# Will this change to a Trainium2 kernel pass its check?

The kernel runs 3 model parts in a row (tinystar, lstm, stablelm) on the 8 cores of one Trainium2 chip. It is written with Tile and Bass and kept as a source tree under src/, which a build step joins into one file. The check builds it, runs it in the instruction-level simulator with the race detector on, and compares the outputs with a reference. The source before the change passes.

## The change

~~~diff
--- a/src/common/order.py
+++ b/src/common/order.py
@@ -51,8 +51,9 @@
     def arrived(self, lane, tensor):
         for dma, n in self.arrivals.get(tensor.name, ()):
             lane.wait(dma, n)
-    def load(self, lane, out, in_, *tensors, engine=None):
-        n = lane.mark((engine or self.lanes.nc.sync).dma_start(out=out, in_=in_), 16)
+    def load(self, lane, out, in_, *tensors, engine=None, run=None):
+        cap = {"max_dma_last_dim": run} if run else {}
+        n = lane.mark((engine or self.lanes.nc.sync).dma_start(out=out, in_=in_, **cap), 16)
         if tensors:
             self.done(lane, *tensors)
         return n
--- a/src/common/stream.py
+++ b/src/common/stream.py
@@ -1,7 +1,7 @@
 RING = 10
 class Load:
-    def __init__(self, tensor, *copies):
-        self.tensor, self.copies, self.names = tensor, copies, [tensor.name]
+    def __init__(self, tensor, *copies, run=None):
+        self.tensor, self.copies, self.names, self.run = tensor, copies, [tensor.name], run
     def over(self, *tensors):
         self.names += [t.name for t in tensors]
         return self
@@ -36,7 +36,7 @@
             s.sp.wait(lane, lane.n)
             s.claim(s.sp, *load.names)
             for out, in_ in load.copies:
-                s.load(lane, out, in_)
+                s.load(lane, out, in_, run=load.run)
             s.hand(lane, load.tensor)
             s.arrivals.setdefault(load.tensor.name, []).append((lane, lane.n))
             self.sent += 1
--- a/src/duet.py
+++ b/src/duet.py
@@ -40,14 +40,14 @@
     def pieces(self):
         low, high = (0, 1), (2, 3)
         return (
-            (self.pump(1), self.second_drive, self.own_inputs(0), self.by_step(2), self.by_step(3), self.drive(1, low), self.turn(1)),
-            (self.pump(1), self.own_inputs(1), self.drive(1, high), self.turn(3)),
-            (self.pump(1), self.project(0), self.first_rows, self.by_step(4), self.by_step(5), self.drive(2, low), self.turn(2)),
-            (self.pump(1), self.own_inputs(2), self.drive(2, high), self.statistics, self.by_step(6), self.by_step(7), self.turn(3)),
-            (self.pump(1), self.own_inputs(3), self.turned, self.drive(3, low), self.turn(2)),
-            (self.pump(1), self.drive(3, high), self.qkv(0)),
-            (self.pump(1), self.qkv(1), self.project(1), self.turn(1)),
-            (self.pump(1), self.qkv(2), self.project(2)),
+            (self.pump(2), self.second_drive, self.own_inputs(0), self.by_step(2), self.by_step(3), self.drive(1, low), self.turn(1)),
+            (self.pump(2), self.own_inputs(1), self.drive(1, high), self.turn(1)),
+            (self.pump(2), self.project(0), self.first_rows, self.by_step(4), self.by_step(5), self.drive(2, low), self.turn(1)),
+            (self.pump(2), self.own_inputs(2), self.drive(2, high), self.statistics, self.by_step(6), self.by_step(7), self.turn(1)),
+            (self.pump(2), self.own_inputs(3), self.turned, self.drive(3, low), self.turn(1)),
+            (self.pump(2), self.drive(3, high), self.qkv(0)),
+            (self.pump(2), self.qkv(1), self.project(1)),
+            (self.pump(2), self.qkv(2), self.project(2)),
         )
     def sends(self):
         ls, sl, gather = self.ls, self.sl, self.exchange.gather
--- a/src/schedule.py
+++ b/src/schedule.py
@@ -25,7 +25,7 @@
     w_back, w_in, h0a, h0b, c0, *rest = lstm_load.loads(ins, c, ls)
     start = [c0.over(slots[6]), *rest, w_v.over(slots[6]), h0a.over(slots[0]), w_q.over(slots[0]), h0b.over(slots[1]), w_k.over(slots[1])]
     wkv, w_q1, w_o1 = second[:3]
-    return [*first, *keys[0], *keys[1], wkv, w_q1, w_o1, *second[3:9], w_back, w_in, *keys[2], *keys[3], *second[9:], *keys[4], *start,
+    return [*first, wkv, *keys[0], w_q1, w_o1, *second[3:9], w_back, w_in, *keys[1], *keys[2], *keys[3], *second[9:], *keys[4], *start,
             *(half for pair in keys[5:] for half in pair), *values, w_o]
 def run(tc, ins, outs):
     nc = tc.nc
--- a/src/stablelm/load.py
+++ b/src/stablelm/load.py
@@ -32,7 +32,7 @@
 def cache(tensors, src, parts=1):
     n = CHUNK // parts
     view = lambda b: src[b:b + n].rearrange("b h (hi lo) e -> (h hi) b (lo e)", lo=4)
-    return [Load(t, (t[:, k * n:(k + 1) * n, :], view(CHUNK * i + k * n))) for i, t in enumerate(tensors) for k in range(parts)]
+    return [Load(t, (t[:, k * n:(k + 1) * n, :], view(CHUNK * i + k * n)), run=512) for i, t in enumerate(tensors) for k in range(parts)]
 def weights(ins, p):
     view = lambda name: ins["stablelm_w_" + name].rearrange("(k p) n -> p k n", p=P)
     return [Load(t, (t[:], view(name))) for t, name in zip((*p.w, p.w_o), "qkvo")]
--- a/src/tinystar/attend.py
+++ b/src/tinystar/attend.py
@@ -1,7 +1,7 @@
 from src.common.order import Section
 from src.common.types import P, Act, Alu, Axis
 from src.tinystar.config import E, GROUPS, JT, PER, ROWS, upper
-PASS = (0, 2, 1, 3)
+PASS = (3, 1, 2, 0)
 class Attend:
     def __init__(self, s, arena, c, p, l):
         self.s, self.nc, self.arena, self.c, self.p, self.l = s, s.lanes.nc, arena, c, p, l
@@ -155,7 +155,7 @@
                     a.invert(g - 1)
                 if j == 3 and g:
                     a.divide(g - 1)
-                if j % 2 and g + 1 < GROUPS:
+                if j % 2 == 0 and g + 1 < GROUPS:
                     a.score(4 * (g + 1) + j // 2)
                     a.top(4 * (g + 1) + j // 2)
             if g + 1 < GROUPS:
--- a/src/tinystar/layers.py
+++ b/src/tinystar/layers.py
@@ -7,12 +7,12 @@
         exchange.gather(p.kvall[l][:], p.kv[:])
         if l == 0:
             start.later(lanes, arena, c, p, ins, gap, vectors)
-        attend.run(lanes, arena, c, p, l, stream, (7, 12)[l])
+        attend.run(lanes, arena, c, p, l, stream, (7, 14)[l])
         if l == 0:
             start.second_vectors(lanes, arena, c, p)
             lanes.nc.gpsimd.memset(p.qt[E:E + 1, :, :], 0.0)
             between()
         else:
             before_last()
-        ffn.run(lanes, arena, c, p, l, keys, stream, ((1, 8), (1, 12))[l])
+        ffn.run(lanes, arena, c, p, l, keys, stream, ((1, 6), (1, 12))[l])
 
--- a/src/tinystar/project.py
+++ b/src/tinystar/project.py
@@ -44,6 +44,7 @@
                 lane.mark(nc.vector.tensor_scalar(dst, src, SCALE, bias, Alu.mult, Alu.add))
             else:
                 lane.mark(nc.scalar.activation(dst, src, Act.Identity, bias=bias, scale=SCALE))
+            s.give(2 + n, lane)
             s.done(lane, arena.pairs[1 + n // 2])
     p.slots.free(s, w)
     s.done(s.pe, p.ht, *arena.pairs[1:])
@@ -59,6 +60,8 @@
         keys_values(s, arena, p, l, tiles)
         s.done(s.pe, p.xn, c.ident)
         queries(s, arena, p, l, p.slots.take(), tiles)
+        if l:
+            cached.turn(s, 1)
         s.done(s.dve, p.ht, p.rstd)
         s.done(s.act, p.ht)
 
~~~

## Review

No result is in hand yet; the diff alters load pumping, key turning, the attend order, the give calls in tinystar/project.py and DMA shapes. How do give, done, claim, hand, arrived and mark work in src/common/order.py?

~~~text
$ cat -n src/common/order.py | sed -n '1,66p'
1	class Lane:
2	    def __init__(self, engine, sem):
3	        self.engine, self.sem, self.n, self.seen = engine, sem, 0, {}
4	    def mark(self, inst, by=1):
5	        inst.then_inc(self.sem, by)
6	        self.n += by
7	        return self.n
8	    def wait(self, other, n):
9	        if n > self.seen.get(other, 0):
10	            self.engine.wait_ge(other.sem, n)
11	            self.seen[other] = n
12	    def wait_self(self):
13	        self.wait(self, self.n)
14	class Lanes:
15	    def __init__(self, tc):
16	        nc = tc.nc
17	        self.tc, self.nc = tc, nc
18	        self.pe = Lane(nc.tensor, tc.alloc_semaphore("lane_pe"))
19	        self.act = Lane(nc.scalar, tc.alloc_semaphore("lane_act"))
20	        self.dve = Lane(nc.vector, tc.alloc_semaphore("lane_dve"))
21	        self.pool = Lane(nc.gpsimd, tc.alloc_semaphore("lane_pool"))
22	        self.sp = Lane(nc.sync, None)
23	        self.dmas = []
24	    def dma(self, name):
25	        lane = Lane(None, self.tc.alloc_semaphore(name))
26	        self.dmas.append(lane)
27	        return lane
28	class Section:
29	    def __init__(self, lanes, name):
30	        self.lanes, self.name, self.keys, self.credits, self.arrivals = lanes, name, {}, {}, {}
31	        self.ends, self.hands = {}, []
32	        self.pe, self.act, self.dve, self.pool, self.sp = lanes.pe, lanes.act, lanes.dve, lanes.pool, lanes.sp
33	    def _all(self):
34	        return [self.pe, self.act, self.dve, self.pool, self.sp, *self.lanes.dmas]
35	    def __enter__(self):
36	        for lane in self._all():
37	            lane.n, lane.seen = 0, {}
38	        self.guard = self.lanes.tc.tile_critical(name=self.name, done=self.keys)
39	        self.guard.__enter__()
40	        return self
41	    def done(self, lane, *tensors):
42	        self.ends.setdefault(lane, {}).update((t.name, t) for t in tensors)
43	    def hand(self, lane, *tensors, skip=0):
44	        self.hands.append((lane, lane.n + skip, tensors))
45	    def give(self, what, lane, n=None):
46	        self.credits.setdefault(what, []).append((lane, lane.n if n is None else n))
47	    def claim(self, lane, *what):
48	        for one in what:
49	            for other, n in self.credits.pop(one, ()):
50	                lane.wait(other, n)
51	    def arrived(self, lane, tensor):
52	        for dma, n in self.arrivals.get(tensor.name, ()):
53	            lane.wait(dma, n)
54	    def load(self, lane, out, in_, *tensors, engine=None):
55	        n = lane.mark((engine or self.lanes.nc.sync).dma_start(out=out, in_=in_), 16)
56	        if tensors:
57	            self.done(lane, *tensors)
58	        return n
59	    def __exit__(self, *args):
60	        if args[0] is None:
61	            for lane, n, tensors in self.hands:
62	                self.keys.setdefault((lane.sem, min(n, lane.n)), []).extend(t[:] for t in tensors)
63	            for lane in self._all():
64	                if lane.n:
65	                    self.keys.setdefault((lane.sem, lane.n), []).extend(t[:] for t in self.ends.get(lane, {}).values())
66	        return self.guard.__exit__(*args)
~~~

The order file showed that claim pops credits and makes the lane wait. What does the loop around the added give(2 + n, lane) in src/tinystar/project.py do, and what gives are already present there?

~~~text
$ cat -n src/tinystar/project.py | sed -n '1,63p'
1	from src.common import norm
2	from src.common.order import Section
3	from src.common.types import P, Act, Alu
4	from src.tinystar.config import B_A, B_KV, B_Q, D, E, G_A, HALF, HEADS, KT, PER, ROWS, SCALE
5	def normed(s, arena, c, p, l, gain, bias):
6	    vec = p.vec[l]
7	    ready = norm.centre(s, p.xn[:, 0:HALF], p.x[0][:], p)
8	    ready = norm.centre(s, p.xn[:, HALF:D], p.x[1][:], p)
9	    tiles = []
10	    for h, lane in enumerate((s.dve, s.act)):
11	        ps = arena.bank16(6 + h)
12	        n = norm.turn(s, c, 6 + h, ps, [p.xn[:, k::KT] for k in range(3 * h, 3 * h + 3)], ready)
13	        lane.wait(s.pe, n)
14	        for i in range(3):
15	            k = 3 * h + i
16	            out = norm.scale(s, lane, p.ht[:, k, :], ps[:, i * P:(i + 1) * P], vec[:, gain + k:gain + k + 1], vec[:, bias + k:bias + k + 1])
17	            tiles.append((lane, out))
18	    return tiles
19	def chain(s, out, weights, p, tiles):
20	    for k in range(KT):
21	        s.pe.wait(*tiles[k])
22	        last = s.lanes.nc.tensor.matmul(out, lhsT=weights(k), rhs=p.ht[:, k, :], start=k == 0, stop=k == KT - 1)
23	    return s.pe.mark(last)
24	def keys_values(s, arena, p, l, tiles):
25	    out = arena.bank(0)[:, 0:P]
26	    n = chain(s, out, lambda k: p.wkv[l][:, k, :], p, tiles)
27	    s.dve.wait(s.pe, n)
28	    s.dve.mark(s.lanes.nc.vector.tensor_scalar(p.kv[:], out, p.vec[l][:, B_KV:B_KV + 1], None, Alu.add))
29	    s.hand(s.dve, p.kv)
30	    s.done(s.dve, arena.pairs[0])
31	    s.done(s.pe, p.wkv[l], arena.pairs[0])
32	def queries(s, arena, p, l, w, tiles):
33	    nc = s.lanes.nc
34	    for n in range(HEADS // 2):
35	        out = arena.bank(2 + n)[:, 0:P]
36	        s.claim(s.pe, 2 + n)
37	        ready = chain(s, out, lambda k: w[:, k, n * P:(n + 1) * P], p, tiles)
38	        for half, lane in enumerate((s.act, s.dve)):
39	            h, rows = 2 * n + half, slice(half * E, (half + 1) * E)
40	            dst = p.qt[0:E, h // PER, :].rearrange("p (m h i) -> p m h i", h=PER, i=ROWS)[:, :, h % PER, :]
41	            src, bias = out[rows].rearrange("p (m i) -> p m i", i=ROWS), p.vec[l][rows, B_Q + h:B_Q + h + 1]
42	            lane.wait(s.pe, ready)
43	            if half:
44	                lane.mark(nc.vector.tensor_scalar(dst, src, SCALE, bias, Alu.mult, Alu.add))
45	            else:
46	                lane.mark(nc.scalar.activation(dst, src, Act.Identity, bias=bias, scale=SCALE))
47	            s.done(lane, arena.pairs[1 + n // 2])
48	    p.slots.free(s, w)
49	    s.done(s.pe, p.ht, *arena.pairs[1:])
50	    s.done(s.dve, p.qt, p.vec[l])
51	    s.done(s.act, p.qt, p.vec[l])
52	def run(lanes, arena, c, p, l, cached):
53	    norm.power(lanes, c, p)
54	    with Section(lanes, f"project{l}") as s:
55	        if l:
56	            cached.turn(s, 3, (s.act,))
57	        tiles = normed(s, arena, c, p, l, G_A, B_A)
58	        s.done(s.dve, p.mv, p.xn, *p.x)
59	        keys_values(s, arena, p, l, tiles)
60	        s.done(s.pe, p.xn, c.ident)
61	        queries(s, arena, p, l, p.slots.take(), tiles)
62	        s.done(s.dve, p.ht, p.rstd)
63	        s.done(s.act, p.ht)
~~~

queries has a claim at line 36 and no give. The diff also changes PASS: who waits on and gives score banks in src/tinystar/attend.py, and where is PASS used?

~~~text
$ cat -n src/tinystar/attend.py | sed -n '1,80p'
1	from src.common.order import Section
2	from src.common.types import P, Act, Alu, Axis
3	from src.tinystar.config import E, GROUPS, JT, PER, ROWS, upper
4	PASS = (0, 2, 1, 3)
5	class Attend:
6	    def __init__(self, s, arena, c, p, l):
7	        self.s, self.nc, self.arena, self.c, self.p, self.l = s, s.lanes.nc, arena, c, p, l
8	        self.scored, self.topped, self.based, self.turned, self.weighed, self.mixed = ({} for _ in range(6))
9	        self.rowed, self.inverted, self.ended = {}, {}, {}
10	        self.order = [(g, m) for g in range(GROUPS) for m in PASS]
11	        self.chunks = []
12	    def keys(self):
13	        s, nc, p, kvall = self.s, self.nc, self.p, self.p.kvall[self.l]
14	        by_tile = lambda rows: kvall[rows].rearrange("p r (j i) -> p j r i", i=16)
15	        out = lambda t, rows, j: t[rows, j:j + 4, :].rearrange("p j (r i) -> p j r i", i=16)
16	        low, high = slice(0, E), slice(E, P)
17	        for t, rows in ((p.kt, low), (p.vrow, high)):
18	            for j in (0, 4):
19	                n = s.act.mark(nc.scalar.copy(out(t, rows, j), by_tile(rows)[:, j:j + 4]))
20	            if t is p.kt:
21	                self.keyed = n
22	        s.done(s.act, p.kt, p.vrow, kvall)
23	        s.pe.wait(s.act, n)
24	        ps = self.arena.bank16(7)
25	        for j in range(JT):
26	            last = nc.tensor.transpose(ps[:, j * E:(j + 1) * E], p.vrow[high, j, :], self.c.ident[high, high])
27	        n = s.pe.mark(last)
28	        s.act.wait(s.pe, n)
29	        self.valued = s.act.mark(nc.scalar.copy(p.vt[:], ps[:, 0:JT * E].rearrange("p (j e) -> p j e", e=E)))
30	    def score(self, n):
31	        s, nc, p, (g, m) = self.s, self.nc, self.p, self.order[n]
32	        if n >= 2:
33	            s.pe.wait(s.dve, self.topped[n - 2])
34	        lhs = p.qt[:, g, m * P:(m + 1) * P]
35	        keys = p.kvall[self.l][:].rearrange("p r (j i) -> p j r i", i=16)
36	        nj = 2 * m + 2
37	        for b in range(0, nj, 4):
38	            tiles, last = min(4, nj - b), b + 4 >= nj
39	            out = self.arena.bank(b // 4 if m > 1 else 2)
40	            nc.tensor.matmul(out[:, 0:tiles * P], lhsT=lhs, rhs=keys[:, b:b + tiles], start=True, stop=not last)
41	        self.scored[n] = s.pe.mark(nc.tensor.matmul(out[:, (tiles - 2) * P:tiles * P], lhsT=self.c.ident[:], rhs=p.mask[:], start=False, stop=True))
42	    def top(self, n):
43	        s, (g, m) = self.s, self.order[n]
44	        s.dve.wait(s.pe, self.scored[n])
45	        ps = self.arena.bank(0, 2) if m > 1 else self.arena.bank(2)
46	        col = self.p.top[:, 4 * g + m:4 * g + m + 1]
47	        self.topped[n] = s.dve.mark(self.nc.vector.reduce_max(col, ps[:, 0:(2 * m + 2) * P], axis=Axis.X, negate=True))
48	    def chunk(self):
49	        n = len(self.chunks)
50	        if n >= 2:
51	            self.s.pe.wait(*self.chunks[n - 2])
52	        return self.arena.bank(4 + n % 2)
53	    def base(self, g):
54	        s, nc, p = self.s, self.nc, self.p
55	        ps = self.chunk()[E:E + 1, :]
56	        s.pe.wait(s.dve, self.topped[4 * g + 3])
57	        for m in range(4):
58	            last = nc.tensor.matmul(ps[:, m * P:(m + 1) * P], lhsT=p.top[:, 4 * g + m:4 * g + m + 1], rhs=self.c.ident[:], start=m == 0,
59	                                    stop=m == 3, skip_group_check=True)
60	        n = s.pe.mark(last)
61	        s.dve.wait(s.pe, n)
62	        self.based[g] = s.dve.mark(nc.vector.tensor_copy(p.qt[E:E + 1, g, :], ps))
63	        self.chunks.append((s.dve, self.based[g]))
64	    def turn(self, g, j):
65	        s, nc, p = self.s, self.nc, self.p
66	        first = j // 2 * P
67	        ps = self.chunk()[:, 0:512 - first]
68	        s.pe.wait(s.act, self.keyed)
69	        s.pe.wait(s.dve, self.based[g])
70	        nc.tensor.matmul(ps, lhsT=p.kt[:, j, :], rhs=p.qt[:, g, first:], start=True, stop=False)
71	        mask = p.maskt[:, j % 2].rearrange("p m n -> p (m n)")[:, 0:512 - first]
72	        self.turned[g, j] = s.pe.mark(nc.tensor.matmul(ps, lhsT=self.c.ident[:], rhs=mask, start=False, stop=True))
73	        self.chunks.append(None)
74	    def weigh(self, g, j):
75	        s, p, n = self.s, self.p, 8 * g + j
76	        bank = 4 + (len(self.chunks) - 1) % 2
77	        s.act.wait(s.pe, self.turned[g, j])
78	        if n >= 4:
79	            s.act.wait(s.pe, self.mixed[divmod(n - 4, 8)])
80	        cols = 512 - j // 2 * P
~~~

In src/tinystar/attend.py lines 32-47 both PASS orders alternate the banks 0-1 and bank 2. What does the run loop after line 80 order?

~~~text
$ cat -n src/tinystar/attend.py | sed -n '81,160p'
81	        self.weighed[g, j] = s.act.mark(self.nc.scalar.activation(p.pt[n % 4][:, 0:cols], self.arena.bank(bank)[:, 0:cols], Act.Exp))
82	        self.chunks[-1] = (s.act, self.weighed[g, j])
83	    def mix(self, g, j):
84	        s, nc, p, n = self.s, self.nc, self.p, 8 * g + j
85	        s.pe.wait(s.act, self.weighed[g, j])
86	        if j == 0:
87	            s.pe.wait(s.act, self.valued)
88	            if g >= 2:
89	                s.pe.wait(s.dve, self.ended[g - 2])
90	            if g:
91	                s.pe.wait(s.dve, self.inverted[g - 1])
92	        first, weights = j // 2, p.pt[n % 4]
93	        out = self.arena.bank(6 + g % 2)[0:E, first * P:]
94	        nc.tensor.matmul(out, lhsT=p.vt[:, j, :], rhs=weights[:, 0:512 - first * P], start=j == 0, stop=j == JT - 1, skip_group_check=True)
95	        for m in range(first, 4):
96	            last = nc.tensor.matmul(self.arena.bank(3)[:, m:m + 1], lhsT=weights[:, (m - first) * P:(m - first + 1) * P], rhs=p.ones[:, 0:1],
97	                                    start=j == 0 and m == 0, stop=j == JT - 1, skip_group_check=True)
98	        self.mixed[g, j] = s.pe.mark(last)
99	    def invert(self, g):
100	        s, nc, p = self.s, self.nc, self.p
101	        s.dve.wait(s.pe, self.mixed[g, JT - 1])
102	        self.inverted[g] = s.dve.mark(nc.vector.reciprocal(p.inv[:], self.arena.bank(3)[:, 0:4]))
103	        if g:
104	            s.dve.wait(s.pe, self.rowed[g - 1])
105	        s.dve.wait_self()
106	        for m in range(4):
107	            n = s.dve.mark(nc.vector.tensor_scalar(p.diag[:, m, :], self.c.ident[:], p.inv[:, m:m + 1], None, Alu.mult))
108	        self.diagonal = n
109	    def divide(self, g):
110	        s, nc, p = self.s, self.nc, self.p
111	        ps = self.arena.bank(6 + g % 2)
112	        s.pe.wait(s.dve, self.diagonal)
113	        for m in range(4):
114	            last = nc.tensor.matmul(ps[E:P, m * P:(m + 1) * P], lhsT=p.ones[:], rhs=p.diag[:, m, :], start=m == 0, stop=m == 3, skip_group_check=True)
115	        self.rowed[g] = s.pe.mark(last)
116	        s.act.wait(s.pe, self.rowed[g])
117	        if g:
118	            s.act.wait(s.dve, self.ended[g - 1])
119	        s.dve.wait(s.act, s.act.mark(nc.scalar.copy(p.wide[:], ps[E:P, :])))
120	        view = lambda t: t.rearrange("p (m h i) -> p h m i", h=PER, i=ROWS)
121	        heads = [upper(4 * g + h) for h in range(PER)]
122	        for u in sorted({u for u, _ in heads}):
123	            h0, n = [u for u, _ in heads].index(u), sum(v == u for v, _ in heads)
124	            k = heads[h0][1]
125	            for i in range(n):
126	                out = p.mix[u * E:(u + 1) * E, k + i, :].rearrange("p (m i) -> p m i", i=ROWS)
127	                s.dve.mark(nc.vector.tensor_tensor(out, view(ps[0:E, :])[:, h0 + i], view(p.wide[:])[:, h0 + i], Alu.mult))
128	        self.ended[g] = s.dve.n
129	    def finish(self):
130	        s, p, (b01, b23, b45, b67) = self.s, self.p, self.arena.pairs
131	        s.done(s.pe, p.qt, p.kt, p.kvall[self.l], p.vrow, p.vt, p.top, p.mask, p.maskt, self.c.ident, *p.pt, b01, b23, b45, b67)
132	        s.done(s.pe, p.ones, p.diag)
133	        s.done(s.act, p.vt, p.wide, *p.pt, b45, b67)
134	        s.done(s.dve, p.qt, p.mix, p.top, p.inv, p.diag, p.wide, b01, b23, b45, b67)
135	def run(lanes, arena, c, p, l, stream, loads):
136	    with Section(lanes, f"attend{l}") as s:
137	        a = Attend(s, arena, c, p, l)
138	        a.score(0)
139	        s.sp.wait(s.pe, a.scored[0])
140	        stream.pump(s, loads)
141	        a.top(0)
142	        for n in range(1, 4):
143	            a.score(n)
144	            a.top(n)
145	            if n == 1:
146	                a.keys()
147	        a.base(0)
148	        for g in range(GROUPS):
149	            for j in range(JT):
150	                a.turn(g, j)
151	                a.weigh(g, j)
152	                if j:
153	                    a.mix(g, j - 1)
154	                if j == 0 and g:
155	                    a.invert(g - 1)
156	                if j == 3 and g:
157	                    a.divide(g - 1)
158	                if j % 2 and g + 1 < GROUPS:
159	                    a.score(4 * (g + 1) + j // 2)
160	                    a.top(4 * (g + 1) + j // 2)
~~~

In src/tinystar/project.py the change adds a second cached.turn after queries. Which banks, waits, gives and claims does turn in src/stablelm/keys.py use?

~~~text
$ cat -n src/stablelm/keys.py | sed -n '1,29p'
1	from src.common.types import P
2	from src.stablelm.config import CHUNK
3	BLOCK = 4
4	class Keys:
5	    def __init__(self, lanes, arena, c, p):
6	        self.nc, self.arena, self.c, self.p = lanes.nc, arena, c, p
7	        self.next, self.section, self.copied = 0, None, {}
8	    def turn(self, s, n, lanes=None):
9	        if self.section is not s:
10	            self.section, self.copied = s, {}
11	        nc, lanes = self.nc, lanes or (s.dve, s.act)
12	        for q in range(self.next, self.next + n):
13	            at, ps = q * BLOCK % CHUNK, self.arena.bank16(4 + q % 2)
14	            tensor = self.p.keys[q * BLOCK // CHUNK]
15	            block = tensor[:, at:at + BLOCK, :].rearrange("p b n -> p (b n)")
16	            lane = lanes[q % len(lanes)]
17	            s.arrived(s.pe, tensor)
18	            s.claim(s.pe, 4 + q % 2)
19	            if q - 2 in self.copied:
20	                s.pe.wait(*self.copied[q - 2])
21	            for i in range(8):
22	                last = nc.tensor.transpose(ps[:, i * P:(i + 1) * P], block[:, i * P:(i + 1) * P], self.c.ident[:])
23	            k = s.pe.mark(last)
24	            lane.wait(s.pe, k)
25	            self.copied[q] = (lane, lane.mark((nc.scalar.copy if lane is s.act else nc.vector.tensor_copy)(block, ps)))
26	            s.give(4 + q % 2, *self.copied[q])
27	            s.done(s.pe, tensor, self.c.ident, self.arena.pairs[2])
28	            s.done(lane, tensor, self.arena.pairs[2])
29	        self.next += n
~~~

The diff moves the entries of the load list in src/schedule.py. Which tensors stand in that list and in what order do the sections run?

~~~text
$ cat -n src/schedule.py | sed -n '1,50p'
1	from src.common.arena import Arena
2	from src.common.consts import Consts
3	from src.common.exchange import Exchange
4	from src.common.order import Lanes, Section
5	from src.common.stream import Stream
6	from src.duet import Duet
7	from src.outputs import PARTS, Outputs
8	from src.lstm import load as lstm_load
9	from src.lstm.config import STEPS
10	from src.lstm.plan import Plan as LstmPlan
11	from src.stablelm import load as stablelm_load
12	from src.stablelm.keys import Keys
13	from src.stablelm.plan import Plan as StablelmPlan
14	from src.tinystar import layers as tinystar
15	from src.tinystar import load as tinystar_load
16	from src.tinystar.plan import Plan as TinystarPlan
17	SENDS = 2 + STEPS + STEPS + 1 + PARTS + STEPS // 2 + 2 + 1
18	def all_loads(ins, c, ts, ls, sl):
19	    first, second = tinystar_load.loads(ins, ts, 0), tinystar_load.loads(ins, ts, 1)
20	    halves = stablelm_load.cache(sl.keys, ins["stablelm_k_past"], 2)
21	    keys = [halves[i:i + 2] for i in range(0, len(halves), 2)]
22	    values = stablelm_load.cache(sl.values, ins["stablelm_v_past"], 2)
23	    w_q, w_k, w_v, w_o = stablelm_load.weights(ins, sl)
24	    slots = ts.slots.tensors
25	    w_back, w_in, h0a, h0b, c0, *rest = lstm_load.loads(ins, c, ls)
26	    start = [c0.over(slots[6]), *rest, w_v.over(slots[6]), h0a.over(slots[0]), w_q.over(slots[0]), h0b.over(slots[1]), w_k.over(slots[1])]
27	    wkv, w_q1, w_o1 = second[:3]
28	    return [*first, *keys[0], *keys[1], wkv, w_q1, w_o1, *second[3:9], w_back, w_in, *keys[2], *keys[3], *second[9:], *keys[4], *start,
29	            *(half for pair in keys[5:] for half in pair), *values, w_o]
30	def run(tc, ins, outs):
31	    nc = tc.nc
32	    arena, lanes = Arena(nc), Lanes(tc)
33	    ts, ls, sl = TinystarPlan(arena), LstmPlan(arena), StablelmPlan(arena)
34	    outputs = Outputs(nc, outs)
35	    c = Consts(lanes, arena)
36	    stream = Stream(lanes)
37	    stream.add(all_loads(ins, c, ts, ls, sl))
38	    keys = Keys(lanes, arena, c, sl)
39	    buffers = [*(t[:] for t in (*ts.kvall, *ls.xt, *ls.state, sl.x, *sl.mixall, sl.y2all)), *outputs.buffers()]
40	    vectors = lanes.dma("sl_vectors")
41	    with Exchange(tc, SENDS, buffers) as exchange:
42	        def between():
43	            with Section(lanes, "sl_small") as s:
44	                stablelm_load.small(s, ins, sl, vectors)
45	        def before_last():
46	            with Section(lanes, "sl_columns") as s:
47	                stablelm_load.columns(s, arena, c, sl, 4)
48	        tinystar.run(lanes, arena, c, ts, stream, exchange, ins, between, before_last, keys)
49	        Duet(lanes, arena, c, ls, sl, keys, stream, exchange).run(ts.x, outputs)
50	    nc.sync.dma_start(out=outs[2][:, :], in_=sl.y2all[:].rearrange("b r n -> b (r n)"))
~~~

The diff raises pump(1) to pump(2) and changes turn counts in src/duet.py. Where do the pieces run relative to other work there?

~~~text
$ cat -n src/duet.py | sed -n '1,80p'
1	from src.common import norm
2	from src.common.order import Section
3	from src.lstm import cell, project, start, steps
4	from src.stablelm import attend, heads, load, output
5	class Duet:
6	    def __init__(self, lanes, arena, c, ls, sl, keys, stream, exchange):
7	        self.lanes, self.arena, self.c, self.ls, self.sl, self.stream, self.exchange = lanes, arena, c, ls, sl, stream, exchange
8	        self.keys = keys
9	        self.own = [lanes.dma(f"own{i}") for i in range(5)]
10	    def turn(self, n):
11	        return lambda s: self.keys.turn(s, n)
12	    def pump(self, n):
13	        return lambda s: self.stream.pump(s, n)
14	    def drive(self, i, quarters, step=(0, 1)):
15	        return lambda s: cell.drive(s, self.arena, self.c, self.ls, i, quarters, step)
16	    def second_drive(self, s):
17	        s.pe.wait(s.dve, 2)
18	        self.drive(0, range(4), (1,))(s)
19	    def by_step(self, n):
20	        return lambda s: s.give(("inputs", n // 2), s.dve, cell.by_step(s, s.dve, self.ls, n // 2, n % 2))
21	    def own_inputs(self, i):
22	        def piece(s):
23	            s.sp.wait(s.dve, s.dve.n)
24	            project.own_columns(s, self.c, self.ls, i, self.own[i])
25	        return piece
26	    def project(self, i):
27	        return lambda s: project.pair(s, self.arena, self.c, self.ls, i, 7)
28	    def first_rows(self, s):
29	        project.first_rows(s, self.arena, self.c, self.ls, 6)
30	    def statistics(self, s):
31	        heads.statistics(s, self.sl)
32	        load.own_input(s, self.c, self.sl, self.own[4])
33	    def turned(self, s):
34	        heads.turned(s, self.arena, self.c, self.sl)
35	    def qkv(self, part):
36	        return lambda s: heads.project(s, self.arena, self.c, self.sl, part)
37	    def spread(self, s):
38	        n = heads.rotate(s, self.sl)
39	        heads.spread(s, self.arena, self.c, self.sl, n)
40	    def pieces(self):
41	        low, high = (0, 1), (2, 3)
42	        return (
43	            (self.pump(1), self.second_drive, self.own_inputs(0), self.by_step(2), self.by_step(3), self.drive(1, low), self.turn(1)),
44	            (self.pump(1), self.own_inputs(1), self.drive(1, high), self.turn(3)),
45	            (self.pump(1), self.project(0), self.first_rows, self.by_step(4), self.by_step(5), self.drive(2, low), self.turn(2)),
46	            (self.pump(1), self.own_inputs(2), self.drive(2, high), self.statistics, self.by_step(6), self.by_step(7), self.turn(3)),
47	            (self.pump(1), self.own_inputs(3), self.turned, self.drive(3, low), self.turn(2)),
48	            (self.pump(1), self.drive(3, high), self.qkv(0)),
49	            (self.pump(1), self.qkv(1), self.project(1), self.turn(1)),
50	            (self.pump(1), self.qkv(2), self.project(2)),
51	        )
52	    def sends(self):
53	        ls, sl, gather = self.ls, self.sl, self.exchange.gather
54	        inputs = lambda n: lambda: start.send_inputs(ls, self.exchange, n)
55	        tokens = lambda n: lambda: self.outputs.tokens(self.exchange, ls, n)
56	        rows = lambda i: lambda: self.outputs.rows(self.exchange, ls, i)
57	        return ((inputs(4), inputs(5)), (inputs(6), inputs(7)), (lambda: gather(sl.x[:], ls.first[:]),), (tokens(0), tokens(1)),
58	                (tokens(2), tokens(3), rows(0)), (tokens(4), tokens(5)), (tokens(6), tokens(7), rows(1)), (rows(2),))
59	    def run(self, x, outputs):
60	        self.outputs = outputs
61	        lanes, arena, c, ls, sl = self.lanes, self.arena, self.c, self.ls, self.sl
62	        start.turned(lanes, arena, c, ls, x, self.exchange)
63	        start.start_state(lanes, arena, c, ls)
64	        with Section(lanes, "wait") as s:
65	            self.keys.turn(s, 5)
66	        for n, (pieces, sends) in enumerate(zip(self.pieces(), self.sends())):
67	            steps.run(lanes, arena, c, ls, n, self.exchange, pieces, sends)
68	            if n == 3:
69	                norm.power(lanes, c, sl)
70	        with Section(lanes, "last_rows") as s:
71	            self.stream.pump(s, len(self.stream.loads) - self.stream.sent)
72	            self.keys.turn(s, 32 - self.keys.next)
73	            self.spread(s)
74	            self.project(3)(s)
75	        outputs.rows(self.exchange, ls, 3)
76	        outputs.store(0)
77	        with Section(lanes, "decode") as s:
78	            d = attend.Decode(s, arena, c, sl)
79	            d.prepare()
80	            for g in range(4):
~~~

The load lists refer to slots and halves of weights. What does src/tinystar/load.py put in first and second?

~~~text
$ cat -n src/tinystar/load.py | sed -n '1,45p'
1	import concourse.bass as bass
2	from src.common.stream import Load
3	from src.common.types import P, Alu
4	from src.tinystar.config import B_A, B_KV, B_M, B_Q, B_UP, D, E, G_A, G_M, HEADS, KT, SCALE
5	def first(s, ins, c, p, lane):
6	    view = ins["tinystar_x"].rearrange("(i c) d -> i c d", c=8)[:, bass.ds(c.pid, 1), :]
7	    return s.load(lane, p.xn[:], view.rearrange("i c d -> i (c d)"), p.xn)
8	def key_value_weights(ins, p, l):
9	    view = lambda name: ins[name][l, :, :].rearrange("(p k) n -> p k n", k=KT)
10	    return Load(p.wkv[l], (p.wkv[l][:, :, 0:E], view("tinystar_w_k")), (p.wkv[l][:, :, E:P], view("tinystar_w_v")))
11	def vectors(s, ins, p, l, lane):
12	    load = lambda out, in_: s.load(lane, out, in_, engine=None if l else s.lanes.nc.scalar)
13	    for at, name in ((G_A, "g_a"), (B_A, "b_a"), (G_M, "g_m"), (B_M, "b_m")):
14	        load(p.vec16[l][:, at:at + KT], ins["tinystar_" + name][l, :].rearrange("(p k) -> p k", k=KT))
15	    load(p.vec16[l][:, B_UP:B_Q].rearrange("p (b k) -> p b k", k=KT), ins["tinystar_b_up"][l, :].rearrange("(b p k) -> p b k", p=P, k=KT))
16	    heads = ins["tinystar_b_q"][l, :].rearrange("(h e) -> h e", e=E)
17	    for h, name in enumerate(("b_k", "b_v")):
18	        cols = slice(h * E, (h + 1) * E)
19	        load(p.vrows[l][0:HEADS, cols], heads)
20	        load(p.vrows[l][HEADS:HEADS + 1, cols], ins["tinystar_" + name][l:l + 1, :])
21	    for h, name in enumerate(("b_o", "b_down")):
22	        load(p.rows[l][0:1, h * D:(h + 1) * D], ins["tinystar_" + name][l:l + 1, :])
23	    s.done(lane, p.vrows[l], p.rows[l], p.vec16[l])
24	def vector_columns(s, arena, c, p, l, bank, lane):
25	    nc = s.lanes.nc
26	    n = HEADS + 1
27	    ps = arena.bank16(bank)[:, 0:n]
28	    s.pe.wait(lane, lane.n)
29	    k = s.pe.mark(nc.tensor.transpose(ps, p.vrows[l][:], c.ident[0:n, 0:n]))
30	    s.done(s.pe, p.vrows[l])
31	    s.dve.wait(lane, lane.n)
32	    s.dve.mark(nc.vector.tensor_copy(p.vec[l][:, 0:B_Q], p.vec16[l][:]))
33	    s.dve.wait(s.pe, k)
34	    s.dve.mark(nc.vector.tensor_scalar(p.vec[l][:, B_Q:B_KV], ps[:, 0:HEADS], SCALE, None, Alu.mult))
35	    s.dve.mark(nc.vector.tensor_copy(p.vec[l][:, B_KV:B_KV + 1], ps[:, HEADS:n]))
36	    s.done(s.dve, p.vec[l], p.vec16[l])
37	def blocks(ins, p, l):
38	    view = lambda name: ins[name][l, :, :].rearrange("(p k) n -> p k n", k=KT)
39	    up = view("tinystar_w_up")
40	    down = ins["tinystar_w_down"][l, :, :].rearrange("(b p k) n -> b p k n", p=P, k=KT)
41	    w_o = ins["tinystar_w_o"][l, :, :].rearrange("(u k e) n -> u e k n", u=2, e=E)
42	    loads = [p.slots.load(view("tinystar_w_q")), p.slots.halves(w_o[0], w_o[1])]
43	    return loads + [p.slots.load(up[:, :, b * D:(b + 1) * D]) for b in range(4)] + [p.slots.load(down[b]) for b in range(4)]
44	def loads(ins, p, l):
45	    return [key_value_weights(ins, p, l), *blocks(ins, p, l)]
~~~

The diff changes the pump counts passed to ffn.run in src/tinystar/layers.py. How does src/tinystar/ffn.py use those two counts and the keys?

~~~text
$ cat -n src/tinystar/ffn.py | sed -n '1,70p'
1	from src.common import norm
2	from src.common.order import Section
3	from src.common.types import P, Act, Alu
4	from src.tinystar.config import B_M, B_UP, D, EPS, FFN, G_M, HALF, KT
5	from src.tinystar.project import normed
6	UP_BANKS = (4, 5, 0, 1, 4, 5)
7	def residual(s, arena, c, p, l, lhs, weights, row, ready):
8	    nc, n = s.lanes.nc, 6 * len(weights)
9	    for h in range(2):
10	        cols, out = slice(h * HALF, (h + 1) * HALF), arena.bank(2 + h)[:, 0:HALF]
11	        for k in range(n):
12	            ready(k)
13	            s.arrived(s.pe, weights[k // 6])
14	            nc.tensor.matmul(out, lhsT=lhs[:, k, :], rhs=weights[k // 6][:, k % 6, cols], start=k == 0, stop=False)
15	        bias = p.rows[l][:, row + cols.start:row + cols.stop]
16	        m = s.pe.mark(nc.tensor.matmul(out, lhsT=c.ones[:, 0:P], rhs=bias, start=False, stop=True))
17	        s.dve.wait(s.pe, m)
18	        s.dve.mark(nc.vector.tensor_tensor(p.x[h][:], p.x[h][:], out, Alu.add))
19	        s.dve.wait_self()
20	        s.dve.mark(nc.vector.bn_stats(p.st[:, h, :], p.x[h][:]))
21	def up(s, arena, p, l, weights, tiles):
22	    nc, groups = s.lanes.nc, []
23	    for g, bank in enumerate(UP_BANKS):
24	        s.claim(s.pe, bank)
25	        if g >= 4:
26	            s.pe.wait(s.act, groups[g - 4])
27	        for i in range(4):
28	            t = 4 * g + i
29	            w = weights[t // 6][:, :, t % 6::6]
30	            for k in range(KT):
31	                s.pe.wait(*tiles[k])
32	                last = nc.tensor.matmul(arena.bank(bank)[:, i * P:(i + 1) * P], lhsT=w[:, k, :], rhs=p.ht[:, k, :], start=k == 0, stop=k == KT - 1)
33	            if i == 3 or t % 6 == 5:
34	                n = s.pe.mark(last)
35	            if t % 6 == 5:
36	                p.slots.free(s, weights[t // 6])
37	        s.act.wait(s.pe, n)
38	        for i in range(4):
39	            t = 4 * g + i
40	            n = s.act.mark(nc.scalar.activation(p.hid[:, t, :], arena.bank(bank)[:, i * P:(i + 1) * P], Act.Gelu_apprx_tanh,
41	                                                bias=p.vec[l][:, B_UP + t:B_UP + t + 1]))
42	        groups.append(n)
43	    return groups
44	def run(lanes, arena, c, p, l, cached, stream, loads):
45	    pairs = arena.pairs
46	    with Section(lanes, f"out{l}") as s:
47	        w_o = p.slots.take()
48	        residual(s, arena, c, p, l, p.mix, [w_o], 0, lambda k: None)
49	        p.slots.free(s, w_o)
50	        stream.pump(s, loads[0])
51	        norm.finish_stats(s, p, EPS)
52	        s.done(s.pe, p.mix, p.rows[l], c.ones, pairs[1])
53	        s.done(s.dve, pairs[1], *p.x)
54	    norm.power(lanes, c, p)
55	    with Section(lanes, f"ffn{l}") as s:
56	        if l:
57	            cached.turn(s, 3, (s.act,))
58	        tiles = normed(s, arena, c, p, l, G_M, B_M)
59	        s.done(s.dve, p.mv, p.xn)
60	        ups = [p.slots.take() for _ in range(4)]
61	        groups = up(s, arena, p, l, ups, tiles)
62	        s.done(s.pe, p.ht, p.xn, pairs[0], pairs[2], pairs[3])
63	        s.done(s.act, p.ht, p.hid, p.vec[l], pairs[0], pairs[2], pairs[3])
64	        stream.pump(s, loads[1])
65	        downs = [p.slots.take() for _ in range(4)]
66	        residual(s, arena, c, p, l, p.hid, downs, D, lambda k: s.pe.wait(s.act, groups[k // 4]))
67	        p.slots.free(s, *downs)
68	        s.done(s.pe, p.hid, p.rows[l], pairs[1], c.ident, c.ones)
69	        norm.finish_stats(s, p, EPS)
70	        s.done(s.dve, p.ht, p.vec[l], pairs[1], pairs[3], *p.x)
~~~

The load totals by section need the first pump too. How many loads does src/tinystar/start.py pump before layer 0, and in which section?

~~~text
$ cat -n src/tinystar/start.py | sed -n '1,62p'
1	from src.common import norm
2	from src.common.order import Section
3	from src.common.types import F32, P, Alu
4	from src.tinystar import load
5	from src.tinystar.config import E, EPS, HALF, LAYERS, NEG, ROWS
6	def gaps(nc, gap):
7	    for g in range(P // ROWS):
8	        nc.gpsimd.iota(gap[ROWS * g:ROWS * (g + 1), :], [[-128, 2], [-1, 8], [-8, 16]], base=0, channel_multiplier=8,
9	                       allow_small_or_imprecise_dtypes=True)
10	def rows_beyond(nc, p):
11	    nc.gpsimd.memset(p.qt[E:P, :, :], 0.0)
12	    nc.gpsimd.memset(p.kt[E:P, :, :], 0.0)
13	    nc.gpsimd.memset(p.kt[E:E + 1, :, :], 1.0)
14	    nc.gpsimd.memset(p.ones[:], 1.0)
15	def masks(s, arena, c, p, gap):
16	    nc = s.lanes.nc
17	    s.dve.mark(nc.vector.tensor_scalar(gap[:], gap[:], c.core[:, 0:1], 0.0, Alu.add, Alu.is_ge))
18	    s.dve.wait_self()
19	    n = s.dve.mark(nc.vector.tensor_scalar(p.mask[:], gap[:], 1.0, -NEG, Alu.subtract, Alu.mult))
20	    s.pe.wait(s.dve, n)
21	    ps = arena.bank16(6)[:, 0:2 * P]
22	    for j in range(2):
23	        last = nc.tensor.transpose(ps[:, j * P:(j + 1) * P], p.mask[:, j * P:(j + 1) * P], c.ident[:])
24	    n = s.pe.mark(last)
25	    s.act.wait(s.pe, n)
26	    s.act.mark(nc.scalar.copy(p.maskt[:, :, 0, :], ps.rearrange("p (j n) -> p j n", n=P)))
27	    s.dve.mark(nc.vector.memset(p.maskt[:, :, 1:4, :], 0.0))
28	    s.done(s.dve, gap, p.mask, p.maskt, c.core)
29	    s.done(s.act, p.maskt, arena.pairs[3])
30	    s.done(s.pe, arena.pairs[3])
31	def run(lanes, arena, c, p, stream, ins):
32	    nc = lanes.nc
33	    gap = arena.region("act", skip=36 * 1024).take("gap", [P, 2 * P], F32)
34	    gaps(nc, gap)
35	    rows_beyond(nc, p)
36	    tokens, vectors = lanes.dma("tokens"), [lanes.dma(f"vectors{l}") for l in range(LAYERS)]
37	    with Section(lanes, "start") as s:
38	        load.first(s, ins, c, p, tokens)
39	        stream.pump(s, 2)
40	        load.vectors(s, ins, p, 0, vectors[0])
41	        s.dve.wait(tokens, tokens.n)
42	        for h in range(2):
43	            s.dve.mark(nc.vector.tensor_copy(p.x[h][:], p.xn[:, h * HALF:(h + 1) * HALF]))
44	        s.dve.wait_self()
45	        norm.stats(s, [x[:] for x in p.x], p, EPS)
46	        s.done(s.dve, p.xn, *p.x)
47	        load.vector_columns(s, arena, c, p, 0, 4, vectors[0])
48	        s.done(s.pe, arena.pairs[2], c.ident)
49	        s.done(s.dve, arena.pairs[2])
50	    return gap, vectors
51	def later(lanes, arena, c, p, ins, gap, vectors):
52	    with Section(lanes, "masks") as s:
53	        masks(s, arena, c, p, gap)
54	        load.vectors(s, ins, p, 1, vectors[1])
55	        s.done(s.pe, p.mask, c.ident)
56	def second_vectors(lanes, arena, c, p):
57	    with Section(lanes, "vectors") as s:
58	        load.vector_columns(s, arena, c, p, 1, 5, Arrived())
59	        s.done(s.pe, arena.pairs[2], c.ident)
60	        s.done(s.dve, arena.pairs[2])
61	class Arrived:
62	    n = 0
~~~

The changed line 28 of the schedule puts wkv, which is second[0], ahead of the first key pair. Where does src/stablelm/plan.py place keys and values?

~~~text
$ cat -n src/stablelm/plan.py | sed -n '1,49p'
1	from src.common.types import BF16, F32, P
2	from src.stablelm.config import BATCH, CHUNK, GROUPS, HALF, HEADS, KT, OWN, PER, ROT, RUN
3	KB = 1024
4	VALUES = (("ring", 18 * KB), ("ring", 27 * KB), ("ring", 36 * KB), ("ring", 45 * KB), ("raw", 0), ("ring", 0), ("ring", 54 * KB), ("raw", 8 * KB))
5	class Plan:
6	    def __init__(self, arena):
7	        const = arena.region("const", skip=14 * KB + 512)
8	        self.rows = const.take("sl_rows", [2 * KT, P], BF16)
9	        self.vec = const.take("sl_vec", [P, 2 * KT], F32)
10	        self.bias = const.take("sl_bias", [1, 3 * OWN], BF16)
11	        self.cs16 = const.take("sl_cs16", [P, 4, ROT], BF16)
12	        self.cs = const.take("sl_cs", [P, 4, ROT], F32)
13	        self.stack = const.take("sl_stack", [P, OWN // HEADS], BF16)
14	        self.place = const.take("sl_place", [P, PER], F32)
15	        self.quarter = const.take("sl_quarter", [P, GROUPS], F32)
16	        self.w = [arena.region("ring", skip=skip * KB).take(f"sl_w{n}", [P, KT, OWN], BF16) for n, skip in (("q", 0), ("k", 9), ("v", 54))]
17	        self.w_o = arena.region("ring", skip=9 * KB).take("sl_w_o", [P, KT, OWN], BF16)
18	        keys = arena.region("keys")
19	        self.keys = [keys.take(f"sl_k{i}", [P, CHUNK, RUN], BF16) for i in range(BATCH // CHUNK)]
20	        self.values = [arena.region(name, skip=skip).take(f"sl_v{i}", [P, CHUNK, RUN], BF16) for i, (name, skip) in enumerate(VALUES)]
21	        early = arena.region("act")
22	        self.x = early.take("sl_x", [P, 8, P], BF16)
23	        self.xown = early.take("sl_xown", [P, OWN], BF16)
24	        self.st = early.take("sl_st", [P, 2, 6], F32)
25	        self.mv = early.take("sl_mv", [P, 2], F32)
26	        self.rstd = early.take("sl_rstd", [P, 1], F32)
27	        self.stat = early.take("sl_stat", [P, 8, GROUPS], F32)
28	        early = arena.region("act", skip=3 * KB)
29	        self.qkv = early.take("sl_qkv", [P, 3 * OWN], F32)
30	        self.rot = early.take("sl_rot", [P, 2, 8 * 2 * ROT], F32)
31	        self.qd = early.take("sl_qd", [P, HEADS, P], BF16)
32	        self.qx = early.take("sl_qx", [P, 8, BATCH], BF16)
33	        self.xn = arena.region("act", skip=43904).take("sl_xn", [P, HALF], BF16)
34	        late = arena.region("act", skip=12 * KB)
35	        self.quarters = late.take("sl_quarters", [P, GROUPS, P], F32)
36	        self.turned = late.take("sl_turned", [P, GROUPS, P], F32)
37	        self.back = late.take("sl_back", [P, GROUPS, P], BF16)
38	        self.weights = late.take("sl_weights", [P, GROUPS, P], BF16)
39	        self.px = [late.take(f"sl_px{g}", [P, 2, 8, PER], BF16) for g in range(GROUPS)]
40	        self.y2all = late.take("sl_y2all", [P, 8, OWN], BF16)
41	        self.ht = arena.region("act", skip=26112).take("sl_ht", [P, KT, P], BF16)
42	        late = arena.region("act", skip=26112)
43	        self.m1 = late.take("sl_m1", [P, HEADS, P], BF16)
44	        self.mix32 = late.take("sl_mix32", [P, OWN], F32)
45	        self.mixb = late.take("sl_mixb", [P, OWN], BF16)
46	        self.mixt = [late.take(f"sl_mixt{i}", [P, 2, P // 2], BF16) for i in range(2)]
47	        self.y2 = late.take("sl_y2", [P, OWN], BF16)
48	        self.conv = late.take("sl_conv", [P, 2, P], F32)
49	        self.mixall = [late.take(f"sl_mixall{i}", [P, 8, 2, P // 2], BF16) for i in range(2)]
~~~

Pumped totals before the duet are equal, and the blocks turned before last_rows drop from 23 to 17. Steps now pump 16 loads, and sl_v4 lies at raw 0. Which loads make up start, and where are w_in and w_back placed and read?

~~~text
$ grep -rnE 'Load\(|return \[|w_in|w_back|max_dma|b_in|w_own' src/lstm
src/lstm/project.py:12:        last = nc.tensor.matmul(ps, lhsT=p.w_own[:, k, :], rhs=p.state[i][:, :, k, :], start=k == 0, stop=k == KT - 1)
src/lstm/project.py:24:    s.done(s.pe, p.w_own, p.state[i], p.yt, c.ident, arena.pairs[bank // 2])
src/lstm/cell.py:6:    both = p.w_in[:, 0:2, :]
src/lstm/cell.py:7:    s.dve.mark(s.lanes.nc.vector.tensor_tensor(both, both, p.w_in[:, FT:KT, :], Alu.add))
src/lstm/cell.py:8:    s.done(s.dve, p.w_in)
src/lstm/cell.py:22:            nc.tensor.matmul(out, lhsT=p.w_in[:, k, q * P:(q + 1) * P], rhs=p.xs[i][:, steps[0]:steps[-1] + 1, k, :], start=i > 0 and q % 2 == 0 and k == 0, stop=False,
src/lstm/cell.py:24:        last = nc.tensor.matmul(out, lhsT=p.b_in[:, q * P:(q + 1) * P], rhs=c.ones[:, 0:len(steps) * SEQS], start=False, stop=False,
src/lstm/cell.py:27:    s.done(s.pe, p.w_in, p.b_in, p.xs[i], c.ones, arena.pairs[i % 2])
src/lstm/cell.py:33:            last = nc.tensor.matmul(gates[:, at:at + SEQS], lhsT=p.w_back[:, k, q * P:(q + 1) * P], rhs=state[:, k, :], start=i + t == 0 and q % 2 == 0 and k == 0,
src/lstm/cell.py:37:    s.done(s.pe, p.w_back, arena.pairs[i % 2])
src/lstm/plan.py:21:        self.w_own = const.take("ls_w_own", [P, KT, P], BF16)
src/lstm/plan.py:22:        self.b_in = const.take("ls_b_in", [1, 4 * P], BF16)
src/lstm/plan.py:25:        self.w_in = raw.take("ls_w_in", [P, KT, 4 * P], BF16)
src/lstm/plan.py:26:        self.w_back = raw.take("ls_w_back", [P, KT, 4 * P], BF16)
src/lstm/load.py:7:    return Load(w, *((w[:, :, q * P:(q + 1) * P], view[:, g, bass.ds(pid, 1), :, :].rearrange("p c k u -> p (c k) u")) for q, g in enumerate(GATES)))
src/lstm/load.py:11:    bias = ins["lstm_b_in"].rearrange("(o g c u) -> o g c u", o=1, g=4, c=8)
src/lstm/load.py:12:    b_in = Load(p.b_in, *((p.b_in[:, q * P:(q + 1) * P], bias[:, g, bass.ds(c.pid, 1), :].rearrange("o c u -> o (c u)")) for q, g in enumerate(GATES)))
src/lstm/load.py:15:    w_own = own(c.pid, ins["lstm_w_o"].rearrange("(k p) (c u) -> p c k u", p=P, c=8)).rearrange("p c k u -> p (c k) u")
src/lstm/load.py:16:    h0 = [Load(t, (t[:], ins["lstm_h0"][:, i * HID // 2:(i + 1) * HID // 2])) for i, t in enumerate(p.h0)]
src/lstm/load.py:17:    return [gate_columns(c.pid, p.w_back, ins["lstm_w_back"]), gate_columns(c.pid, p.w_in, ins["lstm_w_in"]), *h0, Load(p.c0, (p.c0[:], c0)),
src/lstm/load.py:18:            Load(p.b_row, (p.b_row[:], b_row)), b_in, Load(p.w_own, (p.w_own[:], w_own))]
~~~

Start holds 9 loads, so 43 loads end before step 0, and step 7 pumps loads 58 and 59, the halves of sl_v4 on ls_w_in; its last readers, the drives, end in step 5. Not read: the config files, CHUNK's value among them, and Tile's ordering between sections. Does the check agree that the changed kernel passes?

## Verdict

1. Load order. Before attend1, 2+7+1+6=16 loads are sent and include both halves of keys[0], ts_wkv1, w_q1 and w_o1. attend1 sends 14, up to load 30, as before, so keys[1] is loaded before ffn1. The two later pumps, 1 and 12, end at 43, the end of start (9 loads).
2. Turns. project1 turns blocks 0-3 and ffn1 4-6; "wait" turns 7-11, the steps 12-16, last_rows 17-31. With four blocks per tensor (32 turns), each tensor is loaded earlier or held by arrived.
3. Bank 5. Block 3 follows queries, which wrote banks 2-7. The new give records both readers, ACT and DVE; claim in keys.py line 18 waits for them.
4. Early values. Steps send loads 44-59: six key halves, then sl_v0 to sl_v4. sl_v4 lands at raw 0 on ls_w_in in step 7; the last drive is in step 5. ls_w_back, at raw 8K, is overwritten in last_rows.
5. Attend. The new PASS still alternates banks 0-1 and 2, so the wait on topped[n-2] holds. At j = 0 the top is issued on DVE after invert(g - 1) where g > 0, and base still waits for the fourth top; no cycle appears.
6. The weightiest risk, sl_v4 over ls_w_in, closes if Tile orders sections by the tiles handed and done, which is likely but was not read.

Forecast: passes.

## The check

~~~text
tile_stack_tinystar_lstm_stablelm.py: 33 modules, 1516 lines
Relative error of output 0 in the simulator: 4.693e-03
Relative error of output 1 in the simulator: 4.977e-03
Relative error of output 2 in the simulator: 6.113e-03
1 passed
~~~

## What the pass rests on

The check passed all three outputs, so the forecast held. The next test takes away the one new guard, the give in queries. Does the fourth turned block then reach bank 5 without an order after the readers of the query result?

In project1 the query chain with n = 3 leaves its result in bank 5, and ACT and DVE read it into ts_qt. The added cached.turn(s, 1) transposes block 3 into bank 5 on PE. The give of 2 + n after each reader lets the claim in keys.py line 18 make PE wait for both. Without it the claim finds no credit: the credit of block 1 was popped by queries, and the wait for block 1's copy says nothing of the query readers. The PE write should race with a read of bank 5.

~~~diff
--- a/src/tinystar/project.py
+++ b/src/tinystar/project.py
@@ -44,7 +44,6 @@
                 lane.mark(nc.vector.tensor_scalar(dst, src, SCALE, bias, Alu.mult, Alu.add))
             else:
                 lane.mark(nc.scalar.activation(dst, src, Act.Identity, bias=bias, scale=SCALE))
-            s.give(2 + n, lane)
             s.done(lane, arena.pairs[1 + n // 2])
     p.slots.free(s, w)
     s.done(s.pe, p.ht, *arena.pairs[1:])
~~~

Worker 1 should raise a PsumBankConflict on PSUM bank 5 in project1, likely between a PE transpose of block 3 and an ACT read of the query result.

~~~text
tile_stack_tinystar_lstm_stablelm.py: 33 modules, 1515 lines
E   concourse.bass_interp.WorkerRaceCondition: Worker process crashed during simulation: 1 (exit code 1), 2 (exit code 1), 3 (exit code 1), 4 (exit code 1), 5 (exit code 1), 6 (exit code 1), 7 (exit code 1), 8 (exit code 1)
E   Worker 1 raised bass_rust.PsumBankConflict: PSUM bank conflict (core 0): PE WRITE(banks45) and the earlier Activation READ(banks45) both use PSUM bank 5, partitions 0-31, and nothing orders them: the earlier instruction is Activation instruction #91 and engine PE is only synchronized with Activation instructions through #87. Two engines may not access one 2048-byte PSUM bank within the same 32-partition quadrant at the same time, reads included and whether or not their bytes overlap (here partitions 0-63 on Activation and 0-127 on PE): the bank is one single-ported RAM per partition and the hardware does not arbitrate. On trn2 the NEFF runs to completion and NRT reports TRAINIUM_NC_ERROR_TYPE_PSUM_COLLISION (NRT_EXEC_COMPLETED_WITH_ERR, code 1004), a colliding read can return corrupted data and a colliding Activation or DVE write is mostly dropped; measured for every pairing of a PE write, an Activation read or write and a DVE read or write in one block, clean across quadrants and across banks. Order the two with a semaphore wait, or put them on different banks. (neuron-cc's sche
E   Prior Instruction I-1284 : ACT Activation wait:S[lane_pe]>=103 out=[dt.bfloat16@timed_kernel/ts_qt_102_set+576:[[1536, 64], [128, 4], [1, 32]]] in=[dt.float32@banks45_set+512:[[1024, 64], [1, 128]], dt.float32@timed_kernel/ts_vec1_130_set+54:[[61, 64], [1, 1]], 0.125, 0] func=ActivationFunctionType.Identity  update:S[lane_act]++1 layer=timed_kernel
E   Current Instruction I-1307 :  PE Matmult out=[dt.bfloat16@banks45_set+1024:[[2048, 128], [1, 128]]] in=[dt.bfloat16@timed_kernel/ident_237_set:[[128, 128], [1, 128]], dt.bfloat16@timed_kernel/sl_k0_191_set+3072:[[4096, 128], [1, 128]]] start_tensor_calc=True stop_tensor_calc=True is_transpose=True tile_size=(128, 128) tile_position=(0, 0)  layer=timed_kernel
E   Prior READ AP: PhysicalAccessPattern(ap=[[1024, 64], [1, 128]], offset=512, dtype=dt.float32, dynamic_ap_info=None, memref='banks45', memsetref='banks45_set', shape_register=None, bass_ap=None)
E   Current WRITE AP: PhysicalAccessPattern(ap=[[2048, 128], [1, 128]], offset=1024, dtype=dt.bfloat16, dynamic_ap_info=None, memref='banks45', memsetref='banks45_set', shape_register=None, bass_ap=None)
E   Prior Instruction Traceback:
E     File "test_sim_stack_tinystar_lstm_stablelm.py", line 1161, in test_tile_stack_tinystar_lstm_stablelm
E       _rtest()
E     File "test_sim_stack_tinystar_lstm_stablelm.py", line 867, in test_tile_stack_tinystar_lstm_stablelm
E       _ret = tile_stack_tinystar_lstm_stablelm_kernel(tc, ins, outs)
E     File "src/main.py:9, in tile_stack_tinystar_lstm_stablelm_kernel
E       schedule__run(tc, ins, outs)
E     File "src/schedule.py:48, in schedule__run
E       tinystar_layers__run(lanes, arena, c, ts, stream, exchange, ins, between, before_last, keys)
E     File "src/tinystar/layers.py:6, in tinystar_layers__run
E       tinystar_project__run(lanes, arena, c, p, l, keys)
E     File "src/tinystar/project.py:61, in tinystar_project__run
E       tinystar_project__queries(s, arena, p, l, p.slots.take(), tiles)
E     File "src/tinystar/project.py:46, in tinystar_project__queries
E       lane.mark(nc.scalar.activation(dst, src, common_types__Act.Identity, bias=bias, scale=tinystar_config__SCALE))
E   Current Instruction Traceback:
E     File "test_sim_stack_tinystar_lstm_stablelm.py", line 1161, in test_tile_stack_tinystar_lstm_stablelm
E       _rtest()
E     File "test_sim_stack_tinystar_lstm_stablelm.py", line 867, in test_tile_stack_tinystar_lstm_stablelm
E       _ret = tile_stack_tinystar_lstm_stablelm_kernel(tc, ins, outs)
E     File "src/main.py:9, in tile_stack_tinystar_lstm_stablelm_kernel
E       schedule__run(tc, ins, outs)
E     File "src/schedule.py:48, in schedule__run
E       tinystar_layers__run(lanes, arena, c, ts, stream, exchange, ins, between, before_last, keys)
E     File "src/tinystar/layers.py:6, in tinystar_layers__run
E       tinystar_project__run(lanes, arena, c, p, l, keys)
E     File "src/tinystar/project.py:63, in tinystar_project__run
E       cached.turn(s, 1)
E     File "src/stablelm/keys.py:22, in turn
E       last = nc.tensor.transpose(ps[:, i * common_types__P:(i + 1) * common_types__P], block[:, i * common_types__P:(i + 1) * common_types__P], self.c.ident[:])
E   (The other workers' errors are in this exception's `raised`, and on stderr.)
1 failed
~~~

## Why

In src/tinystar/project.py, queries leaves the n = 3 result in bank 5, which ACT and DVE read. The added cached.turn(s, 1) has PE transpose block 3 into the same bank; the new give(2 + n, lane) records both readers, and the claim in src/stablelm/keys.py line 18 makes PE wait on lane_act and lane_dve. The changed kernel passed; without that give, the run failed with a PsumBankConflict on bank 5, PE's write being unordered after ACT's read. The runs do not isolate DVE's credit, the load order, sl_v4 over ls_w_in, or PASS.

In project1, the versions that passed had either no turn after queries or one whose claim found the readers' credits; the version with that turn and no such credits failed.

Read before the verdict: src/common/order.py:1-66, src/tinystar/project.py:1-63, src/tinystar/attend.py:1-80, src/tinystar/attend.py:81-160, src/stablelm/keys.py:1-29, src/schedule.py:1-50, src/duet.py:1-80, src/tinystar/load.py:1-45, src/tinystar/ffn.py:1-70, src/tinystar/start.py:1-62, src/stablelm/plan.py:1-49.
